# Will this change to a Trainium2 kernel pass its check?

The kernel runs 3 model parts in a row (siglip, confl, internlm) on the 8 cores of one Trainium2 chip. It is written with Tile and Bass and kept as a source tree under src/, which a build step joins into one file. The check builds it, runs it in the instruction-level simulator with the race detector on, and compares the outputs with a reference. The source before the change passes.

## The change

~~~diff
--- a/src/common/sems.py
+++ b/src/common/sems.py
@@ -3,7 +3,7 @@
 vec_in1 vec_in2 vec_in3 qk_pe qk_dve qk_act v_pe
 v_act v_dve res_pe h1_act h1_dve vec_in cst_dve vec_pe vec_dve rot_pe rot_dve
 rot_act tab_pe tab_dve norm_in glu_pe glu_act glu_dve cv_pe cv_dve cv_tr
-cv_act window nb_pe nb_dve ns_dve sent sent0 il_rms il_new il_pt norm_in2 y2_pe y2_act kt_pe kt_act il_pe il_dve il_act il_sq fold_dve il_fold
+cv_act window val_in nb_pe nb_dve ns_dve sent sent0 il_rms il_new il_pt norm_in2 y2_pe y2_act kt_pe kt_act il_pe il_dve il_act il_sq fold_dve il_fold
 fold_pe fold_w fold_k hand_pe y_dve""".split()
 HALVES = ["own_pe", "own_dve", "own_act", "res_in"]
 REMOTE = ["gat0", "gat1", "sct00", "sct01", "sct10", "sct11", "conv", "yout0", "yout1", "yout2", "last", "free", "hello", "rms"]
--- a/src/common/warm.py
+++ b/src/common/warm.py
@@ -2,9 +2,6 @@
     zeros = a["sel"][:, 0, 16:17].broadcast_to([128, 512])
     for _ in range(n):
         nc.tensor.matmul(a.f32(bank), a["ident"][:, :], zeros, start=True, stop=True, skip_group_check=True)
-def shift(nc, a, n, bank):
-    for _ in range(n):
-        nc.tensor.matmul(a.f32(bank, 1), a["ident"][:, :], a["sel"][:, 0, 16:17], start=True, stop=True, skip_group_check=True)
 def table(nc, a, func, i):
     nc.scalar.activation(a["junk"][0:1, i : i + 1], a["ident32"][0:1, 0:1], func)
 
--- a/src/internlm/mix.py
+++ b/src/internlm/mix.py
@@ -29,8 +29,8 @@
         for b in range(half * n, half * n + n, 2):
             part, c = divmod(b, plan.VB)
             if b % plan.KB == 0:
-                for which in (0, 100):
-                    t.wait_ge(*stream.at(plan.VAL[b // plan.KB] + which))
+                for ready in plan.loaded(s, stream, b // plan.KB):
+                    t.wait_ge(*ready)
             for i in range(2):
                 last = b % n == n - 2 and i == 1
                 x = t.matmul(out[:, b % n : b % n + 2, :], a[f"v{part}"][:, c // 2, i, :], weights[:, b // 2, i, :, :], start=False, stop=last, skip_group_check=True)
--- a/src/internlm/plan.py
+++ b/src/internlm/plan.py
@@ -1,5 +1,6 @@
 KEY = range(40, 48)
 VAL = range(50, 58)
+POOL = 4
 W = range(60, 66)
 WO = 66
 KB, KQ, VB = 16, 8, 32
@@ -14,11 +15,19 @@
         stream.load(eng, KEY[c], a["kTc"][:, KB * c : KB * c + KB, :].rearrange("p b e -> p (b e)"), src[c, :, :])
 def values(eng, a, stream, ins, chunks):
     for c in chunks:
-        src = ins["internlm_v_past"][KB * c : KB * c + KB].rearrange("(n z) k (p x) e -> z p (n k) (x e)", z=2, x=2)
-        part, lo = divmod(KB * c, VB)
-        for z in range(2):
-            out = a[f"v{part}"][64 * z : 64 * z + 64, lo // 2 : lo // 2 + KB // 2, :, :].rearrange("p n x e -> p n (x e)")
-            stream.load(eng, VAL[c] + 100 * (1 - z), out, src[z])
+        for z, (out, src) in enumerate(pairs(a, ins, c)):
+            stream.load(eng, VAL[c] + 100 * (1 - z), out, src)
+def pairs(a, ins, c):
+    src = ins["internlm_v_past"][KB * c : KB * c + KB].rearrange("(n z) k (p x) e -> z p (n k) (x e)", z=2, x=2)
+    part, lo = divmod(KB * c, VB)
+    for z in range(2):
+        yield a[f"v{part}"][64 * z : 64 * z + 64, lo // 2 : lo // 2 + KB // 2, :, :].rearrange("p n x e -> p n (x e)"), src[z]
+def values_pool(nc, a, s, ins):
+    for c in range(POOL, 8):
+        for out, src in pairs(a, ins, c):
+            nc.gpsimd.dma_start(out=out, in_=src).then_inc(s.val_in, 16)
+def loaded(s, stream, c):
+    return [(s.val_in, 32 * (c - POOL + 1))] if c >= POOL else [stream.at(VAL[c] + i) for i in (0, 100)]
 def weights(eng, a, stream, ins):
     for i, n in enumerate("qkv"):
         for t in range(2):
--- a/src/prologue.py
+++ b/src/prologue.py
@@ -67,10 +67,6 @@
     iplan.last(nc.sync, a, stream, ins)
     wait(s.gat[0], 6)
     values(3, 4)
-    wait(s.sct[1][1], 6)
-    keys(7, 8)
-    wait(s.gat[1], 7)
-    values(4, 8)
 def columns(nc, a, s, vs, vt, vc):
     ps = a.f32(7, vs.w)
     nc.tensor.wait_ge(s.col_act, 1)
--- a/src/schedule.py
+++ b/src/schedule.py
@@ -10,6 +10,7 @@
 from src.confl import plan as cplan
 from src.confl import qkv as cqkv
 from src.internlm import keys, mix, scores, spread
+from src.internlm import plan as iplan
 from src.internlm import qkv as iqkv
 from src.siglip import attn as sattn
 from src.siglip import chain as schain
@@ -17,7 +18,7 @@
 from src.siglip import start
 ACT = mybir.ActivationFunctionType
 BF = mybir.dt.bfloat16
-def blocks(nc, a, s, stream, vs, vc, full):
+def blocks(nc, a, s, stream, ins, vs, vc, full):
     S, C = (lambda n: a["vecS"][:, vs.col[n] :]), (lambda n: a["vecC"][:, vc.col[n] :])
     C1 = lambda n: C(n)[:, 0:1]
     key = lambda c: keys.chunk(nc, a, s, stream, c, (4, 7))
@@ -127,6 +128,10 @@
     down2(0, 1, {})
     own.seed(nc, a, s, 1, 5, 256)
     up2(1, 0, {2: lambda: got(1, 5, 0.5, True)})
+    nc.scalar.wait_ge(s.sct[1][1], ARRIVE * 6)
+    iplan.keys(nc.scalar, a, stream, ins, (7,))
+    outputs.arrived(nc.scalar, s.yout0, 2)
+    nc.scalar.nop().then_inc(s.fin, 1)
     def last_norm():
         own.average(nc, a, s, 1, 5)
         chain.final(nc, a, s, 1, 5)
@@ -144,6 +149,7 @@
     for send in rest:
         send()
     mix.scatter(nc, a, s)
+    iplan.values_pool(nc, a, s, ins)
     warm(nc, a, 9, 0)
 def tail(nc, a, s, full):
     outputs.send(nc, s, s.yout1, (full[2], a["y1_1"][:, :], 0))
@@ -170,7 +176,7 @@
         start.run(nc, a, s, stream, a["vecS"][:, vs.col["b_q"] :], lambda: prologue.first_columns(nc, a, s, vs), lambda: prologue.columns(nc, a, s, vs, vt, vc),
                   lambda: prologue.small(nc, a, s, stream, ins))
         prologue.bulk(nc, a, s, stream, ins, pid)
-        blocks(nc, a, s, stream, vs, vc, full)
+        blocks(nc, a, s, stream, ins, vs, vc, full)
         tail(nc, a, s, full)
         own.rows(nc, a, s, 0, own.place(a, 0, 5, 256))
         mix.values(nc, a, s, stream)
@@ -182,8 +188,6 @@
         outputs.arrived(nc.scalar, s.yout2, 1)
         nc.scalar.nop().then_inc(s.fin3, 1)
         mix.project(nc, a, s, stream, 7)
-        outputs.arrived(nc.sync, s.yout0, 2)
-        nc.sync.nop().then_inc(s.fin, 1)
         exchange.sent(nc, s)
         nc.gpsimd.wait_ge(s.sent0, outputs.ENGINES.bit_count() * 5)
         nc.gpsimd.wait_ge(s.hello, 16)
--- a/src/siglip/attn.py
+++ b/src/siglip/attn.py
@@ -1,5 +1,4 @@
 from src.common import attention, gains, mlp
-from src.common.warm import shift
 from src.siglip import chain, ff, plan, qkv
 from src.siglip.config import D, DH
 def run(nc, a, s, stream):
@@ -7,7 +6,6 @@
     k = lambda hd: a["kT"][:, hd, :]
     v = lambda c, hd: a["V"][:, c, hd * DH : hd * DH + DH]
     mix = lambda hd, h: a["mixT"][0:DH, hd, h * 256 : h * 256 + 256]
-    shift(nc, a, 45, 2)
     for sem in (s.qk_dve, s.qk_act):
         nc.tensor.wait_ge(sem, 2)
     def fill():
~~~

## Review

The change moves internlm value chunks 4 to 7 to gpsimd and key chunk 7 to scalar. What does src/prologue.py queue on which engine, and in which order, around the removed waits?

~~~text
$ cat -n src/prologue.py | sed -n '1,80p'
1	from src.common import consts, exchange, gains, vectors
2	from src.common.exchange import ARRIVE
3	from src.confl import plan as cplan
4	from src.internlm import plan as iplan
5	from src.siglip import entry, qkv
6	from src.siglip import plan as splan
7	def first(nc, a, s, stream, ins, vs, vc, vt):
8	    pid = nc.scalar.partition_id()
9	    entry.load(nc, a, s, ins, pid)
10	    splan.vectors(vs, ins)
11	    vectors.load(nc.sync, vs, a["rowS"], s.vec_in, slice(splan.FIRST))
12	    splan.load(nc, a, stream, ins)
13	    consts.make(nc, a, s)
14	    exchange.prepare(nc, s)
15	    cplan.vectors(vc, vt, ins)
16	    iplan.vectors(vc, vt, ins)
17	    cplan.vectors_pid(vc, ins, pid)
18	    vectors.load(nc.sync, vs, a["rowS"], s.vec_in1, slice(splan.FIRST, None))
19	    vectors.load(nc.sync, vt, a["rowT"], s.vec_in3)
20	    vectors.load(nc.sync, vc, a["rowC"], s.vec_in2, slice(-cplan.PIDS))
21	    vectors.load(nc.scalar, vc, a["rowC"], s.vec_in2, slice(-cplan.PIDS, None))
22	    here = nc.sync.partition_id()
23	    nc.tensor.wait_ge(s.con_dve, 1)
24	    return here
25	def first_columns(nc, a, s, vs):
26	    ps = a.f32(7, vs.w)
27	    vectors.columns(nc, a, vs, a["rowS"], ps, (s.vec_in, 16 * splan.FIRST), s.vec_pe, slice(0, 18))
28	    nc.scalar.wait_ge(s.vec_pe, 1)
29	    nc.scalar.copy(a["biasA"][:, :], ps[:, 0:9])
30	    nc.scalar.copy(a["gainA"][:, :], ps[:, 9:18]).then_inc(s.col_act, 1)
31	def small(nc, a, s, stream, ins):
32	    for eng in (nc.scalar, nc.gpsimd):
33	        eng.wait_ge(s.gat[1], ARRIVE)
34	    gains.load(nc.gpsimd, a, s, ins)
35	    splan.load_rows(nc, a, stream, ins)
36	    cplan.load_rows(nc, a, stream, ins)
37	def bulk(nc, a, s, stream, ins, pid):
38	    wait = lambda sem, n: nc.sync.wait_ge(sem, ARRIVE * n)
39	    keys = lambda *r: iplan.keys(nc.sync, a, stream, ins, range(*r))
40	    values = lambda *r: iplan.values(nc.sync, a, stream, ins, range(*r))
41	    wait(s.gat[1], 1)
42	    splan.load_rest(nc, a, s, stream, ins)
43	    cplan.load_first(nc, a, stream, ins)
44	    cplan.load(nc, a, stream, ins, cplan.WO)
45	    cplan.load(nc, a, stream, ins, cplan.PW2)
46	    nc.sync.wait_ge(s.vec_pe, 4)
47	    nc.sync.wait_ge(s.window, 1)
48	    keys(0, 3)
49	    wait(s.sct[0][1], 2)
50	    cplan.load(nc, a, stream, ins, cplan.WQ)
51	    keys(3, 4)
52	    wait(s.sct[1][1], 2)
53	    keys(4, 5)
54	    wait(s.sct[0][1], 3)
55	    keys(5, 7)
56	    wait(s.gat[1], 4)
57	    cplan.load_gated(nc, a, s, ins, pid)
58	    iplan.weights(nc.sync, a, stream, ins)
59	    values(0, 2)
60	    cplan.load_norm(nc, a, s, ins)
61	    wait(s.gat[1], 5)
62	    cplan.load_last(nc.sync, a, stream, ins, cplan.F2UP)
63	    values(2, 3)
64	    wait(s.conv, 1)
65	    cplan.load_last(nc.sync, a, stream, ins, cplan.F2DOWN)
66	    wait(s.sct[1][1], 5)
67	    iplan.last(nc.sync, a, stream, ins)
68	    wait(s.gat[0], 6)
69	    values(3, 4)
70	    wait(s.sct[1][1], 6)
71	    keys(7, 8)
72	    wait(s.gat[1], 7)
73	    values(4, 8)
74	def columns(nc, a, s, vs, vt, vc):
75	    ps = a.f32(7, vs.w)
76	    nc.tensor.wait_ge(s.col_act, 1)
77	    vectors.columns(nc, a, vs, a["rowS"], ps, (s.vec_in1, 16 * (len(vs.loads) - splan.FIRST)), s.vec_pe, slice(18, None))
78	    vectors.keep(nc, ps, a["vecS"][:, 0 : vs.w], (s.vec_pe, 2), s.vec_dve)
79	    for i, (vec, row, sem, out) in enumerate(((vt, "rowT", s.vec_in3, "taps"), (vc, "rowC", s.vec_in2, "vecC"))):
80	        ps = a.f32((2, 4)[i], vec.w)
~~~

The removed tail of bulk waited sct[1][1] at 6 arrivals before key chunk 7 and gat[1] at 7 arrivals before value chunks 4 to 7, all on sync. Where in src/schedule.py do the new points sit, and what runs before and after them on scalar, gpsimd and sync?

~~~text
$ cat -n src/schedule.py | sed -n '78,157p'
78	    cqkv.project(nc, a, s, stream, 1, 4, C1)
79	    table(nc, a, ACT.Exp, 2)
80	    cqkv.rotate(nc, a, s, 1)
81	    keep(1, 2)
82	    nc.gpsimd.wait_ge(s.gat[1], ARRIVE * 4)
83	    outputs.send(nc, s, s.yout0, *((full[0], a[f"y0_{h}"][:, :], h) for h in range(2)))
84	    attn.run(nc, a, s, stream, 8, 4, (32, 28, 4), 3, lambda: conv.fold(nc, a, s, C("b_u")[:, 0:2]))
85	    table(nc, a, ACT.Sigmoid, 3)
86	    go(0, 3)
87	    out(0, 3)
88	    key(2)
89	    keep(0, 3)
90	    got(1, 3, 1.0, True)
91	    go(1, 3)
92	    out(1, 3)
93	    keep(1, 3)
94	    for b in range(4):
95	        mlp.free(nc, s, b)
96	    warm(nc, a, 5, 2)
97	    conv.glu(nc, a, s, stream, 0, 5, C1)
98	    warm(nc, a, 4, 2)
99	    conv.glu(nc, a, s, stream, 1, 5, C1)
100	    table(nc, a, ACT.Silu, 4)
101	    nc.tensor.wait_ge(s.kt_act, 6)
102	    conv.taps(nc, a, s)
103	    iqkv.angles(nc, a)
104	    for c in (3, 4):
105	        keys.chunk(nc, a, s, stream, c, (2, 3))
106	    for h in range(2):
107	        own.seed(nc, a, s, h, 4, 256)
108	    nc.tensor.wait_ge(s.kt_act, 10)
109	    conv.norm(nc, a, s, C1)
110	    for j, h in enumerate((1, 0)):
111	        conv.project(nc, a, s, stream, h, (40 + 4 * j, 32 + 2 * j, 8 + 2 * j), {})
112	    ff.fold(nc, a, s, stream, "f2", gains.F2, 2, cplan.F2UP, C("b_f2up")[:, 0:4])()
113	    nc.tensor.wait_ge(s.cv_dve, 4)
114	    for h in (1, 0):
115	        got(h, 4, 1.0, True)
116	        go(h, 4)
117	        out(h, 4)
118	        for c in (5, 6) if h else ():
119	            key(c)
120	        keep(h, 4)
121	    warm(nc, a, 7, 2)
122	    up2 = lambda j, h, hooks: ff.up(nc, a, s, stream, h, "f2", 18 + 4 * j, 6, C("b_f2up"), cplan.F2UP, hooks)
123	    down2 = lambda j, h, hooks, later=None: ff.down(nc, a, s, stream, h, "f2", 18 + 4 * j, (48 + 4 * j, 36 + 4 * j, 12), cplan.F2DOWN, hooks, later)
124	    for t in range(2):
125	        iqkv.fold(nc, a, s, stream, C(f"ilm_g{t}"), t)
126	    up2(0, 1, {})
127	    down2(0, 1, {})
128	    own.seed(nc, a, s, 1, 5, 256)
129	    up2(1, 0, {2: lambda: got(1, 5, 0.5, True)})
130	    def last_norm():
131	        own.average(nc, a, s, 1, 5)
132	        chain.final(nc, a, s, 1, 5)
133	        spread.turn(nc, a, s)
134	    def last_factor():
135	        spread.average(nc, a, s)
136	        spread.factor(nc, a, s)
137	    rest = []
138	    last_norm()
139	    down2(1, 0, {2: last_factor}, rest)
140	    spread.launch(nc, a, s)
141	    key(7)
142	    mix.residual(nc, a, s)
143	    nc.gpsimd.wait_ge(s.gat[1], ARRIVE * 7)
144	    for send in rest:
145	        send()
146	    mix.scatter(nc, a, s)
147	    warm(nc, a, 9, 0)
148	def tail(nc, a, s, full):
149	    outputs.send(nc, s, s.yout1, (full[2], a["y1_1"][:, :], 0))
150	    table(nc, a, ACT.Exp, 5)
151	    iqkv.project(nc, a, s, 7)
152	    iqkv.rotate(nc, a, s)
153	    scores.cached(nc, a, s, lambda: (own.seed(nc, a, s, 0, 5, 256), own.total(nc, a, s, 0, 5, 256)))
154	    scores.softmax(nc, a, s, lambda: own.add(nc, a, s, 0, 5, 256, 0.5))
155	    outputs.arrived(nc.scalar, s.yout1, 1)
156	    nc.scalar.nop().then_inc(s.fin1, 1)
157	def run(tc, ins, outs):
~~~

The change loads tiles named kTc, v0 to v3 by part number. Where in src/ are these names placed in memory, and which other names share those lines?

~~~text
$ grep -rnE 'kTc|"v[0-9]|f"v\{|v\{' src
src/internlm/mix.py:36:                x = t.matmul(out[:, b % n : b % n + 2, :], a[f"v{part}"][:, c // 2, i, :], weights[:, b // 2, i, :, :], start=False, stop=last, skip_group_check=True)
src/internlm/plan.py:14:        stream.load(eng, KEY[c], a["kTc"][:, KB * c : KB * c + KB, :].rearrange("p b e -> p (b e)"), src[c, :, :])
src/internlm/plan.py:20:            out = a[f"v{part}"][64 * z : 64 * z + 64, lo // 2 : lo // 2 + KB // 2, :, :].rearrange("p n x e -> p n (x e)")
src/internlm/scores.py:21:        x = t.matmul(out[:, b, :], a["kTc"][:, b, :], a["qI"][:, b, :], start=b == 0, stop=b == B - 1, skip_group_check=True)
src/internlm/keys.py:5:    t, out = nc.tensor, a["kTc"][:, plan.KB * c : plan.KB * c + plan.KB, :]
src/common/mlp.py:57:    exchange.scatter(nc, s, a[f"recv{h}"][:, u : u + 1, 0:D], a[f"part{h}"][:, u : u + 1, 0:D], s.sct[h][u])
src/common/plan.py:48:    yield chain(94464, 102656, ("v0", BF, 128, 16, 2, 128))
src/common/plan.py:49:    yield chain(102656, 110848, ("v1", BF, 128, 16, 2, 128))
src/common/plan.py:50:    yield chain(112096, 128480, ("v2", BF, 128, 16, 2, 128), ("v3", BF, 128, 16, 2, 128))
src/common/plan.py:55:    yield chain(175584, SLAB, ("kTc", BF, 128, 128, 128))
src/common/own.py:29:    t, ps, recv, sel = nc.tensor, a.f32(BANK + h, W), a[f"recv{h}"], ones(a, h, k)[0]
~~~

src/common/plan.py lines 48 to 55 place v0 to v3 and kTc; v2 and v3 are on line 50. Chunk c covers blocks 16c on, so chunks 4 to 7 write v2 and v3. Which other tiles lie in those bytes?

~~~text
$ cat -n src/common/plan.py | sed -n '1,75p'
1	from concourse import mybir
2	BF, F = mybir.dt.bfloat16, mybir.dt.float32
3	SLAB = 208896
4	def chain(o, end, *items):
5	    out = {}
6	    for name, dtype, *shape in items:
7	        n = 4 if dtype == F else 2
8	        for s in shape[1:]:
9	            n *= s
10	        out[name] = (o, shape, dtype)
11	        o += -(-n // 32) * 32
12	    assert o <= end, (items[0][0], o, end)
13	    return out
14	def constants():
15	    yield chain(0, 2176, ("ident", BF, 128, 128), ("sel", BF, 128, 2, 32), ("gsum", F, 128, 128), ("selg", BF, 4, 128),
16	                ("perm", BF, 128, 128), ("fold", F, 128, 32), ("ident32", F, 128, 128), ("junk", F, 128, 8), ("ones", F, 128, 1), ("parity", F, 128, 2))
17	    yield chain(208352, 208896, ("ones1", F, 1, 128), ("eps", F, 1, 2, 2))
18	    yield chain(2176, 11072, ("biasA", BF, 128, 9), ("gainA", F, 128, 9), ("vecS", F, 128, 64),
19	                ("vecC", F, 128, 64), ("taps", F, 128, 17), ("brow", BF, 4, 8, 288), ("qkvb", F, 128, 6))
20	def owner():
21	    both = lambda name, dtype, n: ((name + "0", dtype, 128, n), (name + "1", dtype, 128, n))
22	    yield chain(11072, 22528, ("xown", F, 128, 2, 288), *both("xn", BF, 288), *both("tmp", F, 288),
23	                *both("hsend", BF, 288), ("st", F, 128, 2, 6), ("mv", F, 128, 2, 2), ("tot", F, 128, 2, 4), ("nw", F, 128, 2, 8),
24	                *both("y0_", BF, 288), *both("y1_", BF, 256), ("y2", BF, 128, 256),
25	                ("selh", BF, 128, 2, 32), ("selgh", BF, 4, 128))
26	def exchange():
27	    both = lambda name, *shape: ((name + "0", BF, *shape), (name + "1", BF, *shape))
28	    yield chain(22528, 55296, *both("hall", 128, 8, 288), *both("part", 128, 2, 1152), *both("recv", 128, 2, 1152), *both("hid", 128, 5, 256))
29	    yield chain(50176, 55296, ("y2all", BF, 128, 8, 256))
30	    yield chain(31744, 40960, ("h1", BF, 128, 9, 512))
31	    yield chain(50176, 55296, ("x64", BF, 64, 1152))
32	def scratch():
33	    yield chain(55296, 67776, ("qT", BF, 128, 2, 512), ("kT", BF, 128, 2, 512), ("V", BF, 128, 4, 144), ("P", BF, 128, 3, 512),
34	                ("PT", BF, 128, 2, 512), ("mixT", BF, 128, 2, 512), ("sm", F, 128, 4, 4))
35	    yield chain(55296, 67776, ("rowS", BF, 1, 5632))
36	    yield chain(67776, 86272, ("cs", BF, 128, 2, 4, 32), ("cexp", BF, 128, 8, 128), ("cosT", BF, 128, 512), ("sinT", BF, 128, 512),
37	                ("swap", BF, 128, 128), ("diag", BF, 128, 15, 128), ("uT", BF, 128, 526), ("qraw", BF, 128, 512), ("kraw", BF, 128, 512),
38	                ("vraw", BF, 128, 2, 256), ("rt", F, 128, 2, 256), ("sig", F, 128, 2, 256), ("cst", F, 128, 4, 6), ("cmv", F, 128, 4, 2),
39	                ("csq", F, 128, 2, 4), ("ctot", F, 128, 2, 4), ("cstall", F, 128, 8, 8), ("cn", BF, 128, 4, 128))
40	    yield chain(68288, 70336, ("inverse", BF, 128, 3, 128))
41	    yield chain(67776, 86272, ("it1", F, 128, 256), ("it2", F, 128, 128), ("rot", F, 128, 128), ("prod", F, 128, 256), ("vT", BF, 128, 128),
42	                ("vN", BF, 128, 128), ("qI", BF, 128, 128, 2), ("sT", F, 128, 256), ("im", F, 128, 6), ("isum", F, 128, 10),
43	                ("iP", F, 128, 2, 129), ("iPz", BF, 128, 2, 2, 2, 64), ("idiag", BF, 128, 2, 128), ("iPT", BF, 128, 2, 64, 2, 2), ("mixI", BF, 128, 2, 128), ("y2o", BF, 128, 256),
44	                ("rms1", F, 128, 1), ("rms", F, 128, 1), ("rscale", F, 128, 1))
45	def weights():
46	    yield chain(86272, 94464, ("normL", BF, 128, 2, 256), ("gcol", BF, 128, 41), ("bcol", BF, 128, 41), ("gain", F, 128, 41))
47	    yield chain(94880, 128480, ("sw_qkv", BF, 128, 3, 9, 144), ("sw_o", BF, 128, 2, 1152), ("sw_up", BF, 128, 9, 538), ("sw_down", BF, 128, 5, 1152))
48	    yield chain(94464, 102656, ("v0", BF, 128, 16, 2, 128))
49	    yield chain(102656, 110848, ("v1", BF, 128, 16, 2, 128))
50	    yield chain(112096, 128480, ("v2", BF, 128, 16, 2, 128), ("v3", BF, 128, 16, 2, 128))
51	    yield chain(128480, 175584, ("cw_f1up", BF, 128, 8, 512), ("cw_f1down", BF, 128, 4, 1024), ("cw_qkv", BF, 128, 3, 8, 128), ("cw_o", BF, 128, 1, 1024),
52	                ("cw_pw1", BF, 128, 2, 8, 128), ("cw_pw2", BF, 128, 1, 1024), ("cw_f2up", BF, 128, 8, 512), ("cw_f2down", BF, 128, 4, 1024))
53	    yield chain(128480, 144864, ("iw_q", BF, 128, 16, 256), ("iw_k", BF, 128, 16, 128), ("iw_v", BF, 128, 16, 128))
54	    yield chain(144864, 153056, ("iw_o", BF, 128, 16, 256))
55	    yield chain(175584, SLAB, ("kTc", BF, 128, 128, 128))
56	    yield chain(191968, 208352, ("rowT", BF, 1, 2048), ("sg_qkv", BF, 128, 3, 9, 144))
57	    yield chain(191968, 201664, ("sg_up", BF, 128, 9, 538))
58	    yield chain(175584, 191968, ("rowC", BF, 1, 4096))
59	def tables():
60	    for part in (constants, owner, exchange, scratch, weights):
61	        yield from part()
~~~

Value chunks 4 to 7 now signal val_in in place of stream semaphores. How does mix.values in src/internlm/mix.py wait for its halves?

~~~text
$ cat -n src/internlm/mix.py | sed -n '1,80p'
1	from src.common import exchange, mlp, outputs
2	from src.common.exchange import ARRIVE
3	from src.common.warm import warm
4	from src.internlm import plan
5	from src.internlm.config import B
6	BANKS = (7, 4)
7	OUT = 0
8	def residual(nc, a, s):
9	    mlp.free(nc, s, 2)
10	    nc.tensor.wait_ge(s.y_dve, 3)
11	    nc.tensor.matmul(a.f32(2, 256), a["perm"][:, :], a["y1_1"][:, :], start=True, stop=True).then_inc(s.y2_pe, 1)
12	    nc.scalar.wait_ge(s.y2_pe, 1)
13	    nc.scalar.copy(a["y2"][:, :], a.f32(2, 256)).then_inc(s.y2_act, 1)
14	    s.pieces[2] = (s.y2_act, 1)
15	def columns(a):
16	    return a["recv1"][:, 0:1, 0:256]
17	def scatter(nc, a, s):
18	    nc.gpsimd.wait_ge(s.y2_act, 1)
19	    exchange.scatter(nc, s, columns(a), a["y2"][:, :].unsqueeze(1), s.free)
20	def values(nc, a, s, stream):
21	    t, n = nc.tensor, B // 2
22	    t.wait_ge(s.il_dve, 7)
23	    t.wait_ge(s.il_act, 5)
24	    weights = a["iPT"][:, :, :, :, :].rearrange("p g n x z -> p n x z g")
25	    for half, bank in enumerate(BANKS):
26	        ps, mine = a.f32(bank, 2 * n), slice(half * n, half * n + n)
27	        out = ps.rearrange("p (g b) -> p b g", g=2)
28	        t.matmul(ps.rearrange("p (g b) -> p g b", g=2), a["vN"][:, :], a["idiag"][:, :, mine], start=True, stop=False, skip_group_check=True)
29	        for b in range(half * n, half * n + n, 2):
30	            part, c = divmod(b, plan.VB)
31	            if b % plan.KB == 0:
32	                for which in (0, 100):
33	                    t.wait_ge(*stream.at(plan.VAL[b // plan.KB] + which))
34	            for i in range(2):
35	                last = b % n == n - 2 and i == 1
36	                x = t.matmul(out[:, b % n : b % n + 2, :], a[f"v{part}"][:, c // 2, i, :], weights[:, b // 2, i, :, :], start=False, stop=last, skip_group_check=True)
37	        x.then_inc(s.il_pe, 1)
38	        eng, copy, sem = ((nc.vector, nc.vector.tensor_copy, s.il_dve), (nc.scalar, nc.scalar.copy, s.il_act))[half]
39	        eng.wait_ge(s.il_pe, 9 + half)
40	        copy(a["mixI"][:, :, mine], ps.rearrange("p (g b) -> p g b", g=2)).then_inc(sem, 1)
41	def gather(nc, a, s):
42	    nc.gpsimd.wait_ge(s.il_dve, 8)
43	    nc.gpsimd.wait_ge(s.il_act, 6)
44	    exchange.gather(nc, s, a["hall0"][:, :, 0:256], a["mixI"][:, :, :].rearrange("p g b -> p (g b)"), s.gat[0])
45	def project(nc, a, s, stream, arrived):
46	    t, ps = nc.tensor, a.f32(OUT, 256)
47	    t.wait_ge(*stream.at(plan.WO))
48	    t.wait_ge(s.free, ARRIVE)
49	    t.matmul(ps, a["ident"][:, :], columns(a)[:, 0, :], start=True, stop=False, skip_group_check=True)
50	    warm(nc, a, 10, 1)
51	    t.wait_ge(s.gat[0], ARRIVE * arrived)
52	    for k in range(16):
53	        r, g = divmod(k, 2)
54	        x = t.matmul(ps, a["hall0"][:, r, g * 128 : g * 128 + 128], a["iw_o"][:, k, :], start=False, stop=k == 15, skip_group_check=True)
55	    x.then_inc(s.il_pe, 1)
56	    nc.vector.wait_ge(s.il_pe, 11)
57	    nc.vector.tensor_copy(a["y2o"][:, :], ps).then_inc(s.il_dve, 1)
58	    nc.gpsimd.wait_ge(s.il_dve, 9)
59	    outputs.send_columns(nc, s, a["y2all"], a["y2o"][:, :], s.last)
~~~

Key loads go through stream.load with the engine as argument. Where is the Stream class and its semaphore allotment by tag defined?

~~~text
$ grep -rnE 'class Stream|stream\.(load|at)\(|class Sems|REMOTE|HALVES' src
src/internlm/mix.py:33:                    t.wait_ge(*stream.at(plan.VAL[b // plan.KB] + which))
src/internlm/mix.py:47:    t.wait_ge(*stream.at(plan.WO))
src/internlm/plan.py:14:        stream.load(eng, KEY[c], a["kTc"][:, KB * c : KB * c + KB, :].rearrange("p b e -> p (b e)"), src[c, :, :])
src/internlm/plan.py:21:            stream.load(eng, VAL[c] + 100 * (1 - z), out, src[z])
src/internlm/plan.py:26:            stream.load(eng, W[2 * i + t], a[f"iw_{n}"][:, 8 * t : 8 * t + 8, :], src)
src/internlm/plan.py:28:    stream.load(eng, WO, a["iw_o"][:, :, :], ins["internlm_w_o"].rearrange("(k p) n -> p k n", p=128))
src/internlm/qkv.py:12:        v.wait_ge(*stream.at(plan.W[2 * i + t]))
src/internlm/keys.py:7:    t.wait_ge(*stream.at(plan.KEY[c]))
src/common/stream.py:2:class Stream:
src/common/sems.py:8:HALVES = ["own_pe", "own_dve", "own_act", "res_in"]
src/common/sems.py:9:REMOTE = ["gat0", "gat1", "sct00", "sct01", "sct10", "sct11", "conv", "yout0", "yout1", "yout2", "last", "free", "hello", "rms"]
src/common/sems.py:10:class Sems:
src/common/sems.py:14:        for n in HALVES:
src/common/sems.py:16:        for n in REMOTE:
src/confl/ff.py:8:    nc.tensor.wait_ge(*stream.at(load))
src/confl/ff.py:19:    mlp.up(nc, a, s, h, n, K, lambda c, m: cols[:, c, m, :], FF, ACT.Silu, lambda m: bias[:, m : m + 1], arrived, stream.at(load), hooks)
src/confl/ff.py:23:    mlp.down(mlp.steps(nc, a, s, h, pieces, D, lhs, FF, a[f"cw_{f}down"], ready, stream.at(load), (), later), hooks)
src/confl/tables.py:8:        v.wait_ge(*stream.at(plan.COS + i))
src/confl/tables.py:34:        nc.tensor.wait_ge(*stream.at(i))
src/confl/attn.py:24:    return mlp.steps(nc, a, s, h, pieces, D, lhs, [128], a["cw_o"], [(s.at_x, outs + 2 * h + 2)], stream.at(plan.WO), (1, 3), banks=(2, 3, 0, 1))
src/confl/plan.py:21:        stream.load(nc.sync, i, a[f"cw_{n}"][:, :, :], rows(ins[f"confl_w_{n}"], k))
src/confl/plan.py:24:    put = lambda i, out, in_: stream.load(nc.sync, i, out, in_)
src/confl/plan.py:33:        stream.load(nc.scalar, i, a["brow"][:, k, 0:256], ins[f"confl_{n}"].rearrange("(g w) -> g w", g=4))
src/confl/plan.py:35:        stream.load(nc.scalar, COS + i, a["cs"][:, i, :, :], ins[f"confl_{n}"].rearrange("(p t) e -> p t e", t=4))
src/confl/plan.py:45:    stream.load(eng, which, a[f"cw_{name}"][:, :, :], rows(ins[f"confl_w_{name}"], k))
src/confl/conv.py:72:    mlp.down(mlp.steps(nc, a, s, h, pieces, D, lhs, [128], a["cw_pw2"], [(s.cv_act, 2 - h)], stream.at(plan.PW2), (1, 3), banks=CV), hooks)
src/confl/qkv.py:15:        nc.tensor.wait_ge(*stream.at(plan.WQ + i))
src/confl/qkv.py:23:        t.wait_ge(*stream.at(plan.WQ + i))
src/siglip/ff.py:10:    nc.tensor.wait_ge(*stream.at(plan.UP))
src/siglip/ff.py:16:    mlp.up(nc, a, s, h, 5 * h, K, w, FF, ACT.Gelu_apprx_tanh, lambda m: bias[:, m : m + 1], 2, stream.at(plan.UP), hooks)
src/siglip/ff.py:20:    nc.tensor.wait_ge(*stream.at(plan.DOWN_T))
src/siglip/ff.py:21:    mlp.down(mlp.steps(nc, a, s, h, (12 + 6 * h, 8 + 6 * h, 4), D, lhs, FF, a["sw_down"], ready, stream.at(plan.DOWN)), hooks)
src/siglip/chain.py:6:        nc.tensor.wait_ge(*stream.at(load))
src/siglip/attn.py:30:    nc.vector.wait_ge(*stream.at(plan.UP))
src/siglip/attn.py:37:    return mlp.steps(nc, a, s, h, (6 * h, 4 * h, 2 * h), D, lhs, [128, 128], a["sw_o"], ready, stream.at(plan.WO), (1, 4), banks=(2, 3, 0, 1))
src/siglip/plan.py:17:        stream.load(nc.scalar, WQ + i, a["sw_qkv"][:, i, :, :], rows(g(n), 9))
src/siglip/plan.py:20:        stream.load(nc.scalar, i, a["brow"][:, i - BO, :], ins[f"siglip_{n}"].rearrange("(g w) -> g w", g=4))
src/siglip/plan.py:23:    put = lambda i, out, in_: stream.load(nc.sync, i, out, in_)
src/siglip/qkv.py:18:    t.wait_ge(*stream.at(plan.WQ + part))
src/siglip/qkv.py:26:    nc.vector.wait_ge(*stream.at(plan.WQ + i))
(41 lines in all)
~~~

Hazards: v2 and v3 over sw_up and sw_down, in the chain at 94880 to 128480; val_in counts 32 to 128 met by mixed transfers; scalar blocking on sct11 or yout0; the removed shift. How does stream.load allot its semaphores?

~~~text
$ cat -n src/common/stream.py | sed -n '1,40p'
1	RING = 16
2	class Stream:
3	    def __init__(self, tc):
4	        self.ring, self.place = [tc.alloc_semaphore(f"load{i}") for i in range(RING)], {}
5	    def at(self, key):
6	        i = self.place[key]
7	        return self.ring[i % RING], 16 * (i // RING + 1)
8	    def load(self, eng, key, out, in_):
9	        assert key not in self.place, key
10	        i = self.place[key] = len(self.place)
11	        if i >= RING:
12	            eng.wait_ge(self.ring[i % RING], 16 * (i // RING))
13	        eng.dma_start(out=out, in_=in_).then_inc(self.ring[i % RING], 16)
~~~

val_in is incremented by eight transfers in a row with waits at partial counts. What do the docs say on the completion order of transfers of one queue and on a wait that different increments can meet?

~~~text
$ grep -rnE '(out of order|in order|FIFO|fifo|semaphore race|different increments|complet.*order|order.*complet)' docs
(library or docs, not printed)
~~~

The search pointed to docs/trainium-docs/engines/05-dma-engines.md, lines 97, 131, 425 and 427. Line 425 says that, when two descriptors share both the SDMA engine and its queue, completion of the later guarantees that the earlier has read its data, but not that it has written it. What exactly holds for queues, rings and completion order?

~~~text
$ cat -n docs/trainium-docs/engines/05-dma-engines.md | sed -n '95,155p'
(library or docs, not printed)
~~~

Lines 145 to 152 say transfers in flight on one semaphore may satisfy a wait with a later transfer's parts. The removed shift was imported by src/siglip/attn.py. Which lines of src/ use the name shift, and which wait on sct11, gat1, s.fin or yout0?

~~~text
$ grep -rnE 'shift|s\.fin\b|yout0|s\.sct\[|s\.gat\[' src
src/prologue.py:33:        eng.wait_ge(s.gat[1], ARRIVE)
src/prologue.py:41:    wait(s.gat[1], 1)
src/prologue.py:49:    wait(s.sct[0][1], 2)
src/prologue.py:52:    wait(s.sct[1][1], 2)
src/prologue.py:54:    wait(s.sct[0][1], 3)
src/prologue.py:56:    wait(s.gat[1], 4)
src/prologue.py:61:    wait(s.gat[1], 5)
src/prologue.py:66:    wait(s.sct[1][1], 5)
src/prologue.py:68:    wait(s.gat[0], 6)
src/prologue.py:70:    wait(s.sct[1][1], 6)
src/prologue.py:72:    wait(s.gat[1], 7)
src/schedule.py:66:    nc.gpsimd.wait_ge(s.sct[1][1], ARRIVE * 3)
src/schedule.py:82:    nc.gpsimd.wait_ge(s.gat[1], ARRIVE * 4)
src/schedule.py:83:    outputs.send(nc, s, s.yout0, *((full[0], a[f"y0_{h}"][:, :], h) for h in range(2)))
src/schedule.py:143:    nc.gpsimd.wait_ge(s.gat[1], ARRIVE * 7)
src/schedule.py:167:    done = {(s.fin, 1): [full[0][:, :]], (s.fin1, 1): [full[2][:, :]], (s.fin3, 1): [full[1][:, :]], (s.fin2, 1): a.listed(None, range(8))}
src/schedule.py:185:        outputs.arrived(nc.sync, s.yout0, 2)
src/schedule.py:186:        nc.sync.nop().then_inc(s.fin, 1)
src/internlm/mix.py:44:    exchange.gather(nc, s, a["hall0"][:, :, 0:256], a["mixI"][:, :, :].rearrange("p g b -> p (g b)"), s.gat[0])
src/internlm/mix.py:51:    t.wait_ge(s.gat[0], ARRIVE * arrived)
src/internlm/spread.py:14:    exchange.gather(nc, s, a["hall1"][:, :, 0:256], a["hsend1"][:, 0:256], s.gat[1])
src/internlm/qkv.py:26:    t.wait_ge(s.gat[1], ARRIVE * arrived)
src/common/warm.py:5:def shift(nc, a, n, bank):
src/common/mlp.py:7:    t.wait_ge(s.gat[h], ARRIVE * arrived)
src/common/mlp.py:57:    exchange.scatter(nc, s, a[f"recv{h}"][:, u : u + 1, 0:D], a[f"part{h}"][:, u : u + 1, 0:D], s.sct[h][u])
src/common/own.py:31:        t.wait_ge(s.sct[h][u], ARRIVE * (k + 1))
src/common/own.py:74:    exchange.gather(nc, s, a[f"hall{h}"][:, :, 0:W], a[f"hsend{h}"][:, 0:W], s.gat[h])
src/common/sems.py:9:REMOTE = ["gat0", "gat1", "sct00", "sct01", "sct10", "sct11", "conv", "yout0", "yout1", "yout2", "last", "free", "hello", "rms"]
src/confl/conv.py:20:    t.wait_ge(s.gat[h], ARRIVE * arrived)
src/confl/qkv.py:42:    t.wait_ge(s.gat[h], ARRIVE * arrived)
src/siglip/attn.py:2:from src.common.warm import shift
src/siglip/attn.py:10:    shift(nc, a, 45, 2)
src/siglip/qkv.py:40:    t.wait_ge(s.gat[h], ARRIVE)
src/siglip/qkv.py:71:    eng.wait_ge(s.gat[h], ARRIVE)
~~~

The shift grep shows three lines, each touched by the change, so no user is left. sct11 is raised by src/common/mlp.py line 57 and waited on in own.py line 31. What sends it, and does scalar work precede it?

~~~text
$ cat -n src/common/mlp.py | sed -n '1,75p'
1	from concourse import mybir
2	from src.common import exchange, tokens
3	from src.common.exchange import ARRIVE
4	ACT = mybir.ActivationFunctionType
5	def up(nc, a, s, h, n, K, w, sizes, func, bias, arrived, loaded, hooks):
6	    t, hall, hid = nc.tensor, a[f"hall{h}"], a[f"hid{h}"]
7	    t.wait_ge(s.gat[h], ARRIVE * arrived)
8	    t.wait_ge(*loaded)
9	    for m, rows in enumerate(sizes):
10	        ps = a.f32((n + m) % 2, 256)
11	        free(nc, s, (n + m) % 2)
12	        if n + m > 1:
13	            t.wait_ge(s.up_act, n + m - 1)
14	        for c in range(K):
15	            i = t.matmul(ps[0:rows, :], w(c, m), tokens.half(hall, c), start=c == 0, stop=c == K - 1)
16	        i.then_inc(s.up_pe, 1)
17	        nc.scalar.wait_ge(s.up_pe, n + m + 1)
18	        nc.scalar.activation(hid[0:rows, m, :], ps[0:rows, :], func, bias=bias(m)[0:rows, 0:1]).then_inc(s.up_act, 1)
19	        hooks.get(m, lambda: None)()
20	def pieces(D):
21	    return [(u, lo, min(512, D - lo)) for u in range(2) for lo in range(0, D, 512)]
22	def free(nc, s, bank):
23	    if bank in s.pieces:
24	        nc.tensor.wait_ge(*s.pieces.pop(bank))
25	def steps(nc, a, s, h, n, D, lhs, sizes, w, ready, loaded, dve=(), later=None, banks=(2, 3)):
26	    t, part, count = nc.tensor, a[f"part{h}"], len(pieces(D)) // 2
27	    def copied(q):
28	        mine = sum(p in dve for p in range(q))
29	        return n[1] + q - mine, n[2] + mine
30	    def step(q, u, lo, cols):
31	        if q == 0:
32	            t.wait_ge(*loaded)
33	        bank = banks[(n[0] + q) % len(banks)]
34	        free(nc, s, bank)
35	        ps, on_dve = a.f32(bank, cols), q in dve
36	        s.pieces[bank] = (s.dn_dve, copied(q + 1)[1]) if on_dve else (s.dn_act, copied(q + 1)[0])
37	        for m, rows in enumerate(sizes):
38	            if q == 0 or (u == 1 and lo == 0):
39	                t.wait_ge(*ready[m] if q == 0 else ready[-1])
40	            i = t.matmul(ps, lhs(m, u), w[0:rows, m, lo : lo + cols], start=m == 0, stop=m == len(sizes) - 1)
41	        i.then_inc(s.dn_pe, 1)
42	        eng = nc.vector if on_dve else nc.scalar
43	        eng.wait_ge(s.dn_pe, n[0] + q + 1)
44	        out = part[:, u, lo : lo + cols]
45	        (eng.tensor_copy(out, ps) if on_dve else eng.copy(out, ps)).then_inc(s.dn_dve if on_dve else s.dn_act, 1)
46	        if q % count == count - 1:
47	            send = lambda: scatter(nc, a, s, h, u, D, copied(q + 1))
48	            send() if later is None else later.append(send)
49	    return [lambda q=q, p=p: step(q, *p) for q, p in enumerate(pieces(D))]
50	def down(todo, hooks):
51	    for q, step in enumerate(todo):
52	        step()
53	        hooks.get(q, lambda: None)()
54	def scatter(nc, a, s, h, u, D, copies):
55	    nc.gpsimd.wait_ge(s.dn_act, copies[0])
56	    nc.gpsimd.wait_ge(s.dn_dve, copies[1])
57	    exchange.scatter(nc, s, a[f"recv{h}"][:, u : u + 1, 0:D], a[f"part{h}"][:, u : u + 1, 0:D], s.sct[h][u])
~~~

docs/trainium-docs/engines/05-dma-engines.md lines 425 and 427 were pointed to earlier. Do they give an order between plain gpsimd transfers issued back to back on one queue?

~~~text
$ cat -n docs/trainium-docs/engines/05-dma-engines.md | sed -n '415,432p'
(library or docs, not printed)
~~~

Line 427 of the DMA page says that a transfer's data has landed once its full increment has arrived, and that sharing a queue does not replace a wait on the semaphore, so val_in's partial counts weigh most. Does the check report them as a semaphore race?

## Verdict

1. The change moves value chunks 4 to 7 from sync to gpsimd, with one semaphore val_in replacing ring semaphores; key 7 and the yout0 wait move to scalar; shift goes.
2. v2 and v3 (plan.py line 50) overlay the sw_ chain of line 47. The old guard was gat[1] at 7 arrivals (prologue.py line 72); schedule.py line 143 now has it on gpsimd ahead of the loads. Closed.
3. Scalar's sct11 wait: down2(0, 1) puts its copies and sends first (mlp.py lines 43 to 48); the tensor engine awaits the same six arrivals (own.py line 31). The yout0 send stands at schedule.py line 83, before it. No cycle seen.
4. Shift: the grep shows three lines, each changed. Closed.
5. Before, each transfer of these chunks had a ring semaphore, reused after a wait (stream.py lines 10 to 13), and mix.py line 33 awaited both halves. Now eight transfers each add 16 to val_in with nothing between them, and the tensor engine waits at 32, 64, 96 and 128. The DMA page says parts of a later transfer can fill an earlier count. For 32, increments of chunk 5 can stand in for chunk 4's; only 128 needs every part. The detector's own rule was not read, but it likely reports the semaphore race at 32.

Forecast: semaphore race.

## The check

~~~text
tile_stack_siglip_confl_internlm.py: 42 modules, 1675 lines
E   concourse.bass_interp.WorkerRaceCondition: Worker process crashed during simulation: 1 (exit code 1), 2 (exit code 1), 3 (exit code 1), 4 (exit code 1), 7 (exit code 1)
E   Worker 1 raised bass_rust.SemaphoreRace: PE (I-4686) waits for semaphore $154 val_in >= 32, which can be met by Pool (I-3936) (incremented it to 16), Pool (I-3937) (incremented it to 32) and also by Pool (I-3942) (incremented it to 112), Pool (I-3943) (incremented it to 128): on hardware the wait may pass after either.
E   (The other workers' errors are in this exception's `raised`, and on stderr.)
1 failed
~~~

## Finding the cause

The check showed a SemaphoreRace on worker 1: the tensor engine's wait for val_in at 32 can be met by Pool I-3936 and I-3937 or by I-3942 and I-3943. Do the other workers name the same semaphore, or another fault?

~~~text
$ grep -rnE '(Race|waits for semaphore|raised|Error)' check.log
30:bass_rust.SemaphoreRace: PE (I-4686) waits for semaphore $154 val_in >= 32, which can be met by Pool (I-3936) (incremented it to 16), Pool (I-3937) (incremented it to 32) and also by Pool (I-3942) (incremented it to 112), Pool (I-3943) (incremented it to 128): on hardware the wait may pass after either.
44:bass_rust.SemaphoreRace: PE (I-4686) waits for semaphore $154 val_in >= 32, which can be met by Pool (I-3936) (incremented it to 16), Pool (I-3937) (incremented it to 32) and also by Pool (I-3942) (incremented it to 112), Pool (I-3943) (incremented it to 128): on hardware the wait may pass after either.
58:bass_rust.SemaphoreRace: PE (I-4686) waits for semaphore $154 val_in >= 32, which can be met by Pool (I-3936) (incremented it to 16), Pool (I-3937) (incremented it to 32) and also by Pool (I-3942) (incremented it to 112), Pool (I-3943) (incremented it to 128): on hardware the wait may pass after either.
72:bass_rust.SemaphoreRace: PE (I-4686) waits for semaphore $154 val_in >= 32, which can be met by Pool (I-3936) (incremented it to 16), Pool (I-3937) (incremented it to 32) and also by Pool (I-3941) (incremented it to 96), Pool (I-3942) (incremented it to 112): on hardware the wait may pass after either.
86:bass_rust.SemaphoreRace: PE (I-4686) waits for semaphore $154 val_in >= 32, which can be met by Pool (I-3936) (incremented it to 16), Pool (I-3937) (incremented it to 32) and also by Pool (I-3942) (incremented it to 112), Pool (I-3943) (incremented it to 128): on hardware the wait may pass after either.
100:E   concourse.bass_interp.WorkerRaceCondition: Worker process crashed during simulation: 1 (exit code 1), 2 (exit code 1), 3 (exit code 1), 4 (exit code 1), 7 (exit code 1)
101:E   Worker 1 raised bass_rust.SemaphoreRace: PE (I-4686) waits for semaphore $154 val_in >= 32, which can be met by Pool (I-3936) (incremented it to 16), Pool (I-3937) (incremented it to 32) and also by Pool (I-3942) (incremented it to 112), Pool (I-3943) (incremented it to 128): on hardware the wait may pass after
102:E   (The other workers' errors are in this exception's `raised`, and on stderr.)
~~~

All five workers' messages name val_in at 32; the one on line 72 gives I-3941 and I-3942 as the other pair. How do the lines of src/internlm/plan.py stand now, for a patch that gives each chunk its own semaphore?

~~~text
$ cat -n src/internlm/plan.py | sed -n '1,40p'
1	KEY = range(40, 48)
2	VAL = range(50, 58)
3	POOL = 4
4	W = range(60, 66)
5	WO = 66
6	KB, KQ, VB = 16, 8, 32
7	def vectors(vec, row, ins):
8	    for t in range(2):
9	        vec.add(f"ilm_g{t}", ins["internlm_g_a"][1024 * t : 1024 * t + 1024], 8)
10	    for n in ("cos", "sin"):
11	        row.add(n, ins[f"internlm_{n}"][0, :], starts=(0, 64))
12	def keys(eng, a, stream, ins, chunks):
13	    src = ins["internlm_k_past"].rearrange("(c b) k (q r) e -> c (b k q) (r e)", b=KB, q=KQ)
14	    for c in chunks:
15	        stream.load(eng, KEY[c], a["kTc"][:, KB * c : KB * c + KB, :].rearrange("p b e -> p (b e)"), src[c, :, :])
16	def values(eng, a, stream, ins, chunks):
17	    for c in chunks:
18	        for z, (out, src) in enumerate(pairs(a, ins, c)):
19	            stream.load(eng, VAL[c] + 100 * (1 - z), out, src)
20	def pairs(a, ins, c):
21	    src = ins["internlm_v_past"][KB * c : KB * c + KB].rearrange("(n z) k (p x) e -> z p (n k) (x e)", z=2, x=2)
22	    part, lo = divmod(KB * c, VB)
23	    for z in range(2):
24	        yield a[f"v{part}"][64 * z : 64 * z + 64, lo // 2 : lo // 2 + KB // 2, :, :].rearrange("p n x e -> p n (x e)"), src[z]
25	def values_pool(nc, a, s, ins):
26	    for c in range(POOL, 8):
27	        for out, src in pairs(a, ins, c):
28	            nc.gpsimd.dma_start(out=out, in_=src).then_inc(s.val_in, 16)
29	def loaded(s, stream, c):
30	    return [(s.val_in, 32 * (c - POOL + 1))] if c >= POOL else [stream.at(VAL[c] + i) for i in (0, 100)]
31	def weights(eng, a, stream, ins):
32	    for i, n in enumerate("qkv"):
33	        for t in range(2):
34	            src = ins[f"internlm_w_{n}"][1024 * t : 1024 * t + 1024, :].rearrange("(p c) n -> p c n", c=8)
35	            stream.load(eng, W[2 * i + t], a[f"iw_{n}"][:, 8 * t : 8 * t + 8, :], src)
36	def last(eng, a, stream, ins):
37	    stream.load(eng, WO, a["iw_o"][:, :, :], ins["internlm_w_o"].rearrange("(k p) n -> p k n", p=128))
~~~

Which lines of src/ use val_in or res_in, whose two transfers are awaited at a full 32 in src/siglip/entry.py?

~~~text
$ grep -rnE 'val_in|res_in|HALVES' src
src/internlm/plan.py:28:            nc.gpsimd.dma_start(out=out, in_=src).then_inc(s.val_in, 16)
src/internlm/plan.py:30:    return [(s.val_in, 32 * (c - POOL + 1))] if c >= POOL else [stream.at(VAL[c] + i) for i in (0, 100)]
src/common/sems.py:6:cv_act window val_in nb_pe nb_dve ns_dve sent sent0 il_rms il_new il_pt norm_in2 y2_pe y2_act kt_pe kt_act il_pe il_dve il_act il_sq fold_dve il_fold
src/common/sems.py:8:HALVES = ["own_pe", "own_dve", "own_act", "res_in"]
src/common/sems.py:14:        for n in HALVES:
src/siglip/entry.py:7:        nc.scalar.dma_start(out=a["x64"][16 * t : 16 * t + 16, :], in_=src).then_inc(s.res_in[t // 2], 16)
src/siglip/entry.py:10:    nc.tensor.wait_ge(s.res_in[h], 32)
~~~

check.log shows five workers' SemaphoreRace messages, each on val_in at 32, with worker 1's repeated on line 101, and val_in occurs on plan.py lines 28 and 30 and sems.py line 6. Does one semaphore per chunk, awaited at its full 32 as entry.py does with res_in, cure the race?

The message names the tensor engine's wait for val_in at 32 and says that Pool I-3936 and I-3937 can meet it, and also I-3942 and I-3943. The new values_pool in src/internlm/plan.py (lines 25 to 28) issues two transfers for each of chunks 4 to 7, each adding 16 to the one val_in, with no wait between them. The new loaded (line 30) asks for 32, 64, 96 and 128, through the wait that the change rewrote in mix.values. By the message the wait may pass on hardware after either pair, so val_in at 32 does not show that chunk 4 has been written. Before the change the transfers of these chunks went through stream.load, each with a ring semaphore, reused after a wait. The switch to one shared val_in set it off.

~~~diff
--- a/src/common/sems.py
+++ b/src/common/sems.py
@@ -3,7 +3,7 @@
 vec_in1 vec_in2 vec_in3 qk_pe qk_dve qk_act v_pe
 v_act v_dve res_pe h1_act h1_dve vec_in cst_dve vec_pe vec_dve rot_pe rot_dve
 rot_act tab_pe tab_dve norm_in glu_pe glu_act glu_dve cv_pe cv_dve cv_tr
-cv_act window val_in nb_pe nb_dve ns_dve sent sent0 il_rms il_new il_pt norm_in2 y2_pe y2_act kt_pe kt_act il_pe il_dve il_act il_sq fold_dve il_fold
+cv_act window nb_pe nb_dve ns_dve sent sent0 il_rms il_new il_pt norm_in2 y2_pe y2_act kt_pe kt_act il_pe il_dve il_act il_sq fold_dve il_fold
 fold_pe fold_w fold_k hand_pe y_dve""".split()
 HALVES = ["own_pe", "own_dve", "own_act", "res_in"]
 REMOTE = ["gat0", "gat1", "sct00", "sct01", "sct10", "sct11", "conv", "yout0", "yout1", "yout2", "last", "free", "hello", "rms"]
@@ -15,6 +15,7 @@
             setattr(self, n, [tc.alloc_semaphore(f"{n}{h}") for h in range(2)])
         for n in REMOTE:
             setattr(self, n, tc.alloc_semaphore(n, fresh=True))
+        self.val_in = [tc.alloc_semaphore(f"val_in{c}") for c in range(4)]
         self.sends = 0
         self.pieces = {}
         self.gat, self.sct = (self.gat0, self.gat1), ((self.sct00, self.sct01), (self.sct10, self.sct11))
--- a/src/internlm/plan.py
+++ b/src/internlm/plan.py
@@ -25,9 +25,9 @@
 def values_pool(nc, a, s, ins):
     for c in range(POOL, 8):
         for out, src in pairs(a, ins, c):
-            nc.gpsimd.dma_start(out=out, in_=src).then_inc(s.val_in, 16)
+            nc.gpsimd.dma_start(out=out, in_=src).then_inc(s.val_in[c - POOL], 16)
 def loaded(s, stream, c):
-    return [(s.val_in, 32 * (c - POOL + 1))] if c >= POOL else [stream.at(VAL[c] + i) for i in (0, 100)]
+    return [(s.val_in[c - POOL], 32)] if c >= POOL else [stream.at(VAL[c] + i) for i in (0, 100)]
 def weights(eng, a, stream, ins):
     for i, n in enumerate("qkv"):
         for t in range(2):
~~~

The check likely passes: each chunk's semaphore receives 16 from each of its two transfers, and the wait at 32 needs both. Three semaphores more than the changed kernel likely fit. A further fault hidden behind the first stop remains possible, since the run ended at the first race.

~~~text
tile_stack_siglip_confl_internlm.py: 42 modules, 1676 lines
Relative error of output 0 in the simulator: 3.753e-03
Relative error of output 1 in the simulator: 5.231e-03
Relative error of output 2 in the simulator: 6.570e-03
1 passed
~~~

The fix was run again with one part left out at a time (lines of the changed kernel):
- src/common/sems.py:6: not needed, the check passes without it.
- src/common/sems.py:18: needed; without it: E   TypeError: 'bass_rust.SemaphoreHandle' object is not subscriptable
- src/internlm/plan.py:28: needed; without it: E   TypeError: 'list' object is not an instance of 'SemaphoreHandle'
- src/internlm/plan.py:30: needed; without it: E   TypeError: 'list' object is not an instance of 'SemaphoreHandle'

What is left of the fix, which passes:

~~~diff
--- a/src/common/sems.py
+++ b/src/common/sems.py
@@ -15,6 +15,7 @@
             setattr(self, n, [tc.alloc_semaphore(f"{n}{h}") for h in range(2)])
         for n in REMOTE:
             setattr(self, n, tc.alloc_semaphore(n, fresh=True))
+        self.val_in = [tc.alloc_semaphore(f"val_in{c}") for c in range(4)]
         self.sends = 0
         self.pieces = {}
         self.gat, self.sct = (self.gat0, self.gat1), ((self.sct00, self.sct01), (self.sct10, self.sct11))
--- a/src/internlm/plan.py
+++ b/src/internlm/plan.py
@@ -25,9 +25,9 @@
 def values_pool(nc, a, s, ins):
     for c in range(POOL, 8):
         for out, src in pairs(a, ins, c):
-            nc.gpsimd.dma_start(out=out, in_=src).then_inc(s.val_in, 16)
+            nc.gpsimd.dma_start(out=out, in_=src).then_inc(s.val_in[c - POOL], 16)
 def loaded(s, stream, c):
-    return [(s.val_in, 32 * (c - POOL + 1))] if c >= POOL else [stream.at(VAL[c] + i) for i in (0, 100)]
+    return [(s.val_in[c - POOL], 32)] if c >= POOL else [stream.at(VAL[c] + i) for i in (0, 100)]
 def weights(eng, a, stream, ins):
     for i, n in enumerate("qkv"):
         for t in range(2):
~~~

## Why

In src/internlm/plan.py the changed values_pool issued two gpsimd transfers for each of value chunks 4 to 7, into v2 and v3, and each of the eight added 16 to val_in with no wait between them. The tensor engine's wait at 32 could therefore be met by increments other than chunk 4's. The check raised SemaphoreRace at that wait, naming Pool I-3936 and I-3937 and also, on worker 1, I-3942 and I-3943. With only the semaphores changed, to one per chunk awaited at 32, the check passed; the moves to gpsimd and scalar stayed. In these runs a wait at a partial sum of one semaphore, fed by eight transfers with no wait between them, failed, while a wait for the whole sum of a chunk's two transfers held, as did the ring semaphores of src/common/stream.py, reused after a wait.

Read before the verdict: src/prologue.py:1-80, src/schedule.py:78-157, src/common/plan.py:1-75, src/internlm/mix.py:1-80, src/common/stream.py:1-40, docs/trainium-docs/engines/05-dma-engines.md:95-155, src/common/mlp.py:1-75, docs/trainium-docs/engines/05-dma-engines.md:415-432.
